# Will this change to a Trainium2 kernel pass its check?

The kernel runs 3 model parts in a row (beit, qwen317, starcoder3) on the 8 cores of one Trainium2 chip. It is written with Tile and Bass and kept as a source tree under src/, which a build step joins into one file. The check builds it, runs it in the instruction-level simulator with the race detector on, and compares the outputs with a reference. The source before the change passes.

## The change

~~~diff
--- a/src/beit/plan.py
+++ b/src/beit/plan.py
@@ -13,7 +13,7 @@
 ]
 FFN = [("fc", (128, 2, KT, 128), BF), ("hid", (128, 2, HID), BF), ("hidT", (128, 2, KH, 128), BF)]
 SEMS = ("c.x0", "c.x1", "c.x2", "c.x3", "c.x4", "c.xo", "c.pb", "l.dv", "l.pl", "l.act", "l.pe", "l.ev", "l.fold", "q.pe", "a.sc", "a.mx", "a.av", "a.dv", "a.t1", "a.me", "a.op", "o.pl")
-FAR = tuple(f"x.s{n}" for n in range(4)) + tuple(f"x.g{n}" for n in range(4)) + ("x.y0",)
+FAR = tuple(f"x.s{n}" for n in range(4)) + tuple(f"x.g{n}" for n in range(4)) + ("x.y0", "x.p0", "x.p1", "x.p2")
 def place(k):
     arena.place(k, WEIGHTS, arena.WA, arena.WB)
     for name, at, limit in (("fr", arena.AGX, arena.RSX), ("bs", arena.RSX, arena.PART)):
--- a/src/common/consts.py
+++ b/src/common/consts.py
@@ -22,7 +22,7 @@
     ident = k["ident"][:].rearrange("p (c t) -> p t c", t=16)
     after(v.tensor_reduce(out=k["same"][:], in_=ident, axis=AX.X, op=ALU.add), k.s["c.pool"], 1).then_inc(dv, 1)
     wide = k["same"][:].unsqueeze(1).to_broadcast([128, 8, 16])
-    after(v.tensor_scalar(out=k["mean8"][:].rearrange("p (c t) -> p c t", t=16), in0=wide, scalar1=0.125, scalar2=None, op0=ALU.mult), dv, FILLED + 1).then_inc(dv, 1)
+    after(v.tensor_scalar(out=k["mean8"][:].rearrange("p (c t) -> p c t", t=16), in0=wide, scalar1=0.125, scalar2=None, op0=ALU.mult), dv, FILLED + 2).then_inc(dv, 1)
 def table(k, func):
     k.act.activation(out=k["tiny"][:, 0:1], in_=k["mhalf"][:, 0:1], func=func)
 def busy(k, count, out):
--- a/src/schedule.py
+++ b/src/schedule.py
@@ -1,6 +1,6 @@
 from src import setup
 from src.beit import down, ln_in, mid, mix, oproj, out, plan as beit, qkv, scores, up
-from src.common import arena, consts, order, stream, vectors
+from src.common import arena, consts, exchange, order, stream, vectors
 from src.common.core import ACTF
 from src.qwen317 import down as q_down, gate_up, ln_in as q_in, mid as q_mid, mix as q_mix, oproj as q_oproj, out as q_out
 from src.qwen317 import plan as qwen, qkv as q_qkv, scores as q_scores, tables
@@ -32,8 +32,14 @@
     setup.later_loads(k)
     first = stream.issue(k, first, qwen.loads_ffn(k, {0: [("a.op", 5), ("x.q1", 16)], 16: [("mm", 17), ("x.qf1", 16)]}), 4)
     stream.issue(k, first, star.loads(k, {0: [("mm", 23)], 26: [("mm", 26)]}), 5)
+    k.pool.memset(k["p"][:, 0, 0, 0:16], 0.0).then_inc(k.s["c.pool"], 0) if False else None
     consts.emit(k)
+    k.dve.memset(k["p"][:, 0, 0, 0:16], 0.0).then_inc(k.s["c.dve"], 1)
+    k.pool.wait_ge(k.s["c.dve"], 9)
+    probe(k, 0)
     beit_qkv(k)
+    k.pool.wait_ge(k.s["q.pe"], 5)
+    probe(k, 2)
     tables.emit(k)
     mid.prepare(k)
     beit_attention(k)
@@ -45,6 +51,10 @@
     for name, count in [("ys", 15), ("hs0", SENDS[0]), ("hs1", SENDS[1])] + [(f"ls{n}", 24 // 5 + (n < 24 % 5)) for n in range(5)]:
         k.pool.wait_ge(k.s[name], 16 * count)
 SENDS = (5, 5)
+def probe(k, n):
+    exchange.gather(k, k["fr2"][:, :, n * 16 : n * 16 + 16], k["p"][:, 0, 0, 0:16], f"x.p{n}", "pp")
+    k.pool.wait_ge(k.s[f"x.p{n}"], 16)
+    k.pool.wait_ge(k.s["pp"], 16 * (n + 1))
 def beit_qkv(k):
     k.pe.wait_ge(k.s["c.dve"], 1)
     consts.busy(k, 12, k.ps[2][:, 512:1024])
@@ -65,6 +75,7 @@
     ln_in.normalize(k, 3)
     ln_in.stats(k, 4)
     ln_in.normalize(k, 4)
+    probe(k, 1)
     ln_in.turn(k, 2)
     ln_in.copy_out(k, 2)
     qkv.matmul(k, 1)
--- a/src/setup.py
+++ b/src/setup.py
@@ -17,7 +17,7 @@
         k.dram[name] = k.nc.dram_tensor(name + "_rows", [tokens, width], BF)
 def semaphores(k):
     order.alloc_far(k, beit.FAR + qwen.FAR + star.FAR)
-    order.alloc(k, order.SHARED + consts.SEMS + vectors.SEMS + beit.SEMS + qwen.SEMS + ("ys", "d.y0", "d.y1", "d.y2c0", "d.y2c1", "d.end"))
+    order.alloc(k, order.SHARED + consts.SEMS + vectors.SEMS + beit.SEMS + qwen.SEMS + ("ys", "pp", "d.y0", "d.y1", "d.y2c0", "d.y2c1", "d.end"))
     stream.alloc(k)
 def first_loads(k):
     vectors.load_columns(k, k.act)
~~~

## Review

The diff adds three gathers named probe that read k["p"] and write k["fr2"], and adds an increment on c.dve. The hunks of src/schedule.py hold the call order. In which order do the engines receive the code around probe 0, probe 1 and probe 2, and what else stands between them?

~~~text
$ cat -n src/schedule.py | sed -n '1,80p'
1	from src import setup
2	from src.beit import down, ln_in, mid, mix, oproj, out, plan as beit, qkv, scores, up
3	from src.common import arena, consts, order, stream, vectors
4	from src.common.core import ACTF
5	from src.qwen317 import down as q_down, gate_up, ln_in as q_in, mid as q_mid, mix as q_mix, oproj as q_oproj, out as q_out
6	from src.qwen317 import plan as qwen, qkv as q_qkv, scores as q_scores, tables
7	from src.starcoder3 import down as s_down, ln_in as s_in, out as s_out, plan as star, up as s_up
8	def run(k):
9	    nc = k.nc
10	    with arena.slab(nc):
11	        setup.place(k)
12	        setup.semaphores(k)
13	        done = {}
14	        with k.tc.tile_critical(name="stack", done=done):
15	            body(k)
16	            order.finish(k, k.s["d.end"])
17	            for name in ("y0", "y1"):
18	                done[(k.s["d." + name], 1)] = [k.dram[name][:, :]]
19	            for j in range(2):
20	                done[(k.s[f"d.y2c{j}"], 1)] = [k[f"y2g{j}"][:]]
21	            done[(k.s["d.end"], 5)] = [t[:] for name, t in k.t.items() if not name.startswith("y2g")] + [p[:] for p in k.ps]
22	        for n, name in enumerate(("y0", "y1")):
23	            nc.sync.dma_start(out=k.outs[n][:, :], in_=k.dram[name][:, :], max_dma_last_dim=2048)
24	        for j in range(2):
25	            nc.sync.dma_start(out=k.outs[2][j * 128 : j * 128 + 128, :], in_=k[f"y2g{j}"][:])
26	def collected(k, name, far, pieces):
27	    k.pool.wait_ge(k.s[far], 16 * pieces)
28	    k.pool.sem_inc(k.s["d." + name], 1)
29	def body(k):
30	    first = setup.first_loads(k)
31	    first = stream.issue(k, first, beit.loads(k)[4:] + qwen.loads(k), 6)
32	    setup.later_loads(k)
33	    first = stream.issue(k, first, qwen.loads_ffn(k, {0: [("a.op", 5), ("x.q1", 16)], 16: [("mm", 17), ("x.qf1", 16)]}), 4)
34	    stream.issue(k, first, star.loads(k, {0: [("mm", 23)], 26: [("mm", 26)]}), 5)
35	    consts.emit(k)
36	    beit_qkv(k)
37	    tables.emit(k)
38	    mid.prepare(k)
39	    beit_attention(k)
40	    beit_ffn(k)
41	    qwen_attention(k)
42	    qwen_ffn(k)
43	    star_layer(k)
44	    collected(k, "y2c1", "x.y2c1", 3)
45	    for name, count in [("ys", 15), ("hs0", SENDS[0]), ("hs1", SENDS[1])] + [(f"ls{n}", 24 // 5 + (n < 24 % 5)) for n in range(5)]:
46	        k.pool.wait_ge(k.s[name], 16 * count)
47	SENDS = (5, 5)
48	def beit_qkv(k):
49	    k.pe.wait_ge(k.s["c.dve"], 1)
50	    consts.busy(k, 12, k.ps[2][:, 512:1024])
51	    consts.means(k)
52	    for i in range(3):
53	        ln_in.stats(k, i)
54	        ln_in.normalize(k, i)
55	    vectors.columns(k)
56	    ln_in.turn(k, 0)
57	    ln_in.biases(k)
58	    ln_in.stats(k, 3)
59	    for kt in range(8):
60	        ln_in.fold(k, kt)
61	    ln_in.copy_out(k, 0)
62	    ln_in.turn(k, 1)
63	    ln_in.copy_out(k, 1)
64	    qkv.matmul(k, 0)
65	    ln_in.normalize(k, 3)
66	    ln_in.stats(k, 4)
67	    ln_in.normalize(k, 4)
68	    ln_in.turn(k, 2)
69	    ln_in.copy_out(k, 2)
70	    qkv.matmul(k, 1)
71	    ln_in.turn(k, 3)
72	    ln_in.copy_out(k, 3)
73	    qkv.matmul(k, 2)
74	    ln_in.turn(k, 4)
75	    ln_in.copy_out(k, 4)
76	    qkv.matmul(k, 3)
77	    qkv.copy_out(k, 1)
78	    qkv.matmul(k, 4)
79	    qkv.copy_out(k, 0)
80	def beit_attention(k):
~~~

The order is shown: consts.emit, then the memset of k["p"] with an increment on c.dve, probe 0, beit_qkv with probe 1 after ln_in.normalize(k, 4), then probe 2 after qkv.copy_out(k, 0). Following the hunk of src/common/consts.py: which instructions increment c.dve, in which emission order, and what are FILLED and the counts that means waits on?

~~~text
$ cat -n src/common/consts.py | sed -n '1,40p'
1	from src.common.core import ALU, AX, BF, F32
2	from src.common.order import after
3	MASKED = -(2.0**100)
4	SEMS = ("c.dve", "c.pool")
5	TABLE = [
6	    ("ident", (128, 128), BF), ("anti", (128, 128), BF), ("mask", (128, 128), BF), ("same", (128, 16), F32), ("mean8", (128, 128), F32),
7	    ("ones", (1, 512), BF), ("mhalf", (128, 4), F32), ("warm", (128, 512), BF), ("tiny", (128, 8), F32),
8	]
9	FILLED = 8
10	def emit(k):
11	    v, g, dv, pl = k.dve, k.pool, k.s["c.dve"], k.s["c.pool"]
12	    for name, value in (("warm", 0.0), ("ident", 0.0), ("anti", 0.0), ("mask", 0.0), ("ones", 1.0), ("mhalf", -0.5)):
13	        v.memset(k[name][:], value).then_inc(dv, 1)
14	    picks = [("ident", ALU.not_equal, 1.0, 0, [[-1, 128]]), ("anti", ALU.not_equal, 1.0, -127, [[1, 128]]), ("mask", ALU.is_ge, MASKED, 0, [[-1, 128]])]
15	    for n, (name, op, fill, base, pattern) in enumerate(picks):
16	        t = k[name][:]
17	        after(g.affine_select(out=t, in_=t, compare_op=op, fill=fill, base=base, pattern=pattern, channel_multiplier=1), dv, n + 2).then_inc(pl, 1)
18	    for h in range(2):
19	        v.memset(k["qz"][h * 64 : h * 64 + 64, 1 - h], 0.0).then_inc(dv, 1)
20	def means(k):
21	    v, dv = k.dve, k.s["c.dve"]
22	    ident = k["ident"][:].rearrange("p (c t) -> p t c", t=16)
23	    after(v.tensor_reduce(out=k["same"][:], in_=ident, axis=AX.X, op=ALU.add), k.s["c.pool"], 1).then_inc(dv, 1)
24	    wide = k["same"][:].unsqueeze(1).to_broadcast([128, 8, 16])
25	    after(v.tensor_scalar(out=k["mean8"][:].rearrange("p (c t) -> p c t", t=16), in0=wide, scalar1=0.125, scalar2=None, op0=ALU.mult), dv, FILLED + 1).then_inc(dv, 1)
26	def table(k, func):
27	    k.act.activation(out=k["tiny"][:, 0:1], in_=k["mhalf"][:, 0:1], func=func)
28	def busy(k, count, out):
29	    for _ in range(count):
30	        k.pe.matmul(out, k["warm"][:, 0:128], k["warm"][:], start=True, stop=True, skip_group_check=True)
~~~

The same hunk moves one wait on c.dve by one count, so every other wait on it matters. Following c.dve from the diff: which lines of src/ name c.dve, FILLED or the tiles fr2 and p, including any wait whose count the added increment could meet early?

~~~text
$ grep -rnE 'c\.dve|FILLED|"fr2"|"p"|f"fr|"pp"|f"x\.p' src
src/schedule.py:49:    k.pe.wait_ge(k.s["c.dve"], 1)
src/common/consts.py:4:SEMS = ("c.dve", "c.pool")
src/common/consts.py:9:FILLED = 8
src/common/consts.py:11:    v, g, dv, pl = k.dve, k.pool, k.s["c.dve"], k.s["c.pool"]
src/common/consts.py:21:    v, dv = k.dve, k.s["c.dve"]
src/common/consts.py:25:    after(v.tensor_scalar(out=k["mean8"][:].rearrange("p (c t) -> p c t", t=16), in0=wide, scalar1=0.125, scalar2=None, op0=ALU.mult), dv, FILLED + 1).then_inc(dv, 1)
src/beit/mix.py:8:    turn.transposes(k, 2 * n + head, k["p"][:, n % 2, head, :], TILES)
src/beit/plan.py:12:    ("psum", (128, 2, HEADS), F32), ("rcp", (128, 2, HEADS), F32), ("mixn", (128, 2, 128), BF), ("mixT", (128, 2, 128), BF), ("nmax", (128, 2, HEADS), F32), ("p", (128, 2, HEADS, T), BF),
src/beit/mid.py:39:    exchange.gather(k, k[f"fr{n}"][:], hs, f"x.g{n}", f"hs{u % 2}")
src/beit/up.py:11:    unfold.emit(k, k["fc"][:, slot], k[f"fr{u}"][:, :, at : at + 128], KT, f"x.g{u}", 16)
src/beit/scores.py:2:from src.common.consts import FILLED
src/beit/scores.py:14:        pe.wait_ge(k.s["c.dve"], FILLED)
src/beit/scores.py:23:    i = k.act.activation(out=k["p"][:, n % 2, head, :], in_=k.ps[head][:, 0:T], func=ACTF.Exp, bias=m, scale=1.0, accum_out=k["psum"][:, n % 2, head : head + 1])
~~~

c.dve counts 6 memsets plus 2 qz memsets, 8 in all; the added memset makes 9 and the tensor_reduce 10, which the new FILLED + 2 equals. "p" has shape (128, 2, HEADS, T), and src/beit/scores.py line 23 writes it. From the plan.py hunk: where are p and fr2 placed, with which neighbours and limits?

~~~text
$ cat -n src/beit/plan.py | sed -n '1,60p'
1	from src.beit.config import HEADS, HID, KH, KT, T, TILES, UNITS
2	from src.common import arena, stream
3	from src.common.core import BF, F32
4	WEIGHTS = [("b_wqkv", (128, 3, KT, 128), BF), ("b_wo", (128, 1024), BF), ("b_wup", (128, KT, HID), BF), ("b_wdn", (128, KH, 1024), BF)]
5	OWNED = [("xo", (128, TILES, 128), BF), ("xb", (128, TILES, 128), F32), ("y0", (128, TILES, 128), BF), ("bl", (128, 128), F32), ("bm", (128, 128), F32)]
6	FIRST = [
7	    ("x", (128, TILES, 1024), BF), ("xn", (128, 2, 1024), BF), ("hc", (128, TILES, KT, 128), BF), ("st12", (128, 2, 12), F32), ("mv2", (128, TILES, 2), F32),
8	    ("ve1", (128, TILES), F32), ("rs1", (128, TILES), F32), ("nm1", (128, TILES), F32), ("bcol", (128, 3), F32), ("bqs", (128, 1), F32),
9	]
10	ATTEND = [
11	    ("v", (128, TILES, 128), BF), ("qz", (128, HEADS, TILES, 128), BF), ("kT", (128, TILES, 128), BF), ("pb", (128, HEADS, 1152), BF), ("pt", (128, HEADS, T), BF),
12	    ("psum", (128, 2, HEADS), F32), ("rcp", (128, 2, HEADS), F32), ("mixn", (128, 2, 128), BF), ("mixT", (128, 2, 128), BF), ("nmax", (128, 2, HEADS), F32), ("p", (128, 2, HEADS, T), BF),
13	]
14	FFN = [("fc", (128, 2, KT, 128), BF), ("hid", (128, 2, HID), BF), ("hidT", (128, 2, KH, 128), BF)]
15	SEMS = ("c.x0", "c.x1", "c.x2", "c.x3", "c.x4", "c.xo", "c.pb", "l.dv", "l.pl", "l.act", "l.pe", "l.ev", "l.fold", "q.pe", "a.sc", "a.mx", "a.av", "a.dv", "a.t1", "a.me", "a.op", "o.pl")
16	FAR = tuple(f"x.s{n}" for n in range(4)) + tuple(f"x.g{n}" for n in range(4)) + ("x.y0",)
17	def place(k):
18	    arena.place(k, WEIGHTS, arena.WA, arena.WB)
19	    for name, at, limit in (("fr", arena.AGX, arena.RSX), ("bs", arena.RSX, arena.PART)):
20	        arena.place(k, [(f"{name}{n}", (128, 8, tiles * 128), BF) for n, (_, tiles) in enumerate(UNITS)], at, limit)
21	    arena.place(k, FIRST + ATTEND, arena.WD, arena.OWN)
22	    arena.place(k, FFN, arena.LIVE, arena.END)
23	def loads(k):
24	    i, out = k.ins, []
25	    for n, name in enumerate(("q", "k", "v")):
26	        out.append((k["b_wqkv"][:, n], i["beit_w_" + name].rearrange("(p k) n -> p k n", k=KT), None))
27	    out.append((k["b_wo"][:], i["beit_w_o"][:, :], None))
28	    up, down = i["beit_w_up"].rearrange("(k p) n -> p k n", p=128), i["beit_w_down"].rearrange("(k p) n -> p k n", p=128)
29	    return out + stream.blocks(k["b_wup"], up, KT, 4, HID) + stream.blocks(k["b_wdn"], down, KH, KH, 1024)
30	W_QKV, W_O, W_UP, W_DN, W_END = range(0, 3), 3, range(4, 8), range(8, 12), 12
~~~

p is placed in FIRST + ATTEND between arena.WD and arena.OWN; fr0 to frN lie in arena.AGX to arena.RSX. Probe 2 reads p[:, 0, 0, 0:16] late, and scores.py line 23 is the activation that writes p[:, n % 2, head]. Following that line: what does the activation wait on for n = 0, and does any of it depend on the pool engine passing probe 2?

~~~text
$ cat -n src/beit/scores.py | sed -n '1,50p'
1	from src.beit.config import ORDER, T
2	from src.common.consts import FILLED
3	from src.common.core import ACTF, ALU, AX
4	from src.common.order import after
5	READ = 2
6	def matmul(k, n, head):
7	    pe, ps, i = k.pe, k.ps[head], ORDER[n]
8	    pe.wait_ge(k.s[f"r{head}"], 2 * (READ + n))
9	    if n == 0:
10	        for p in range(2):
11	            pe.wait_ge(k.s[f"r{p}"], 2 * READ)
12	        pe.wait_ge(k.s["c.pb"], 32)
13	        pe.wait_ge(k.s["c.pool"], 2)
14	        pe.wait_ge(k.s["c.dve"], FILLED)
15	    at, keys = 512 - 128 * i, k["kT"][:].rearrange("p i t -> p (i t)")
16	    for a, b in ((0, 512), (512, T)):
17	        pe.matmul(ps[:, a:b], k["qz"][:, head, i, :], keys[:, a:b], start=True, stop=False)
18	        last = pe.matmul(ps[:, a:b], k["anti"][:], k["pb"][:, head, at + a : at + b], start=False, stop=True)
19	    last.then_inc(k.s["a.sc"], 1)
20	def soft(k, n, head):
21	    s, m = 2 * n + head, k["nmax"][:, n % 2, head : head + 1]
22	    after(k.dve.tensor_reduce(out=m, in_=k.ps[head][:, 0:T], axis=AX.X, op=ALU.max, negate=True), k.s["a.sc"], s + 1).then_inc(k.s["a.mx"], 1)
23	    i = k.act.activation(out=k["p"][:, n % 2, head, :], in_=k.ps[head][:, 0:T], func=ACTF.Exp, bias=m, scale=1.0, accum_out=k["psum"][:, n % 2, head : head + 1])
24	    after(i, k.s["a.mx"], s + 1).then_inc(k.s[f"r{head}"], 2)
25	def done(n):
26	    return 2 * (READ + n + 1)
~~~

scores.py lines 8 to 24 show the exp waiting through a.mx and a.sc on r0, r1, c.pb, c.pool 2 and c.dve; none names x.p2 or pp. Whether code ahead on ACT, DVE or PE waits on pool is open. From src/common/exchange.py: how does gather issue its broadcast, and with which recv and sent semaphores?

~~~text
$ grep -rnE . src/common/exchange.py
1:SCATTER = "R (S t) (c j) -> S (c t) R j"
2:GATHER = "R p f -> S p R f"
3:COLLECT = "R (c t) j -> S (R t) (c j)"
4:FULL = 16
5:def scatter(k, slots, part, recv, sent):
6:    k.pool.remote_dma_broadcast_einops(slots, part, k.s[recv], k.s[sent], rearrange=SCATTER, sizes={"t": 16, "c": 8, "j": 128})
7:def gather(k, every, mine, recv, sent):
8:    k.pool.remote_dma_broadcast_einops(every, mine, k.s[recv], k.s[sent], repeat=GATHER)
9:def collect(k, rows, mine, recv, sent):
10:    k.pool.remote_dma_broadcast_einops(rows, mine, k.s[recv], k.s[sent], repeat=COLLECT, sizes={"t": 16, "c": 8, "j": 128})
~~~

gather passes recv and sent semaphores to a broadcast issued on pool (lines 7 to 8), so each probe reads p by DMA until pp counts. The order of the first exp against probe 2 was not shown by those lines. From qkv.copy_out, just ahead of probe 2: on which engines do the copies run, what do they wait on, and who increments r0, r1 and q.pe?

~~~text
$ cat -n src/beit/qkv.py | sed -n '1,60p'
1	from src.beit.config import DH, KT, SCALE, TILES
2	from src.common.core import ACTF, ALU
3	from src.common.order import after
4	def matmul(k, i):
5	    pe, c = k.pe, slice(i % 2 * 512 + i // 2 * 128, i % 2 * 512 + i // 2 * 128 + 128)
6	    pe.wait_ge(k.s["l.ev"], i + 1)
7	    if i == 0:
8	        pe.wait_ge(k.s["l.fold"], 2 + KT)
9	    for n in range(3):
10	        for kt in range(KT):
11	            w, h = k["b_wqkv"][:, n, kt, :], k["hc"][:, i, kt, :]
12	            lhs, rhs = (w, h) if n < 2 else (h, w)
13	            t = pe.matmul(k.ps[n][:, c], lhs, rhs, start=kt == 0, stop=kt == KT - 1, skip_group_check=True)
14	    t.then_inc(k.s["q.pe"], 1)
15	def copy_out(k, odd):
16	    last = TILES - 1 if not odd else TILES - 2
17	    sel, w = slice(odd, TILES, 2), (TILES - odd + 1) // 2
18	    src = lambda n: k.ps[n][:, odd * 512 : odd * 512 + w * 128].rearrange("p (i t) -> p i t", t=128)
19	    i = k.act.activation(out=k["qz"][0:DH, 0, sel, :], in_=src(0)[0:DH], func=ACTF.Identity, bias=k["bqs"][0:DH, :], scale=SCALE)
20	    after(i, k.s["q.pe"], last + 1).then_inc(k.s["r0"], 1)
21	    i = k.dve.tensor_scalar(out=k["qz"][DH:128, 1, sel, :], in0=src(0)[DH:128], scalar1=SCALE, scalar2=k["bqs"][DH:128, :], op0=ALU.mult, op1=ALU.add)
22	    after(i, k.s["q.pe"], last + 1).then_inc(k.s["r0"], 1)
23	    i = k.dve.tensor_scalar(out=k["kT"][:, sel, :], in0=src(1), scalar1=k["bcol"][:, 1:2], scalar2=None, op0=ALU.add)
24	    after(i, k.s["q.pe"], last + 1).then_inc(k.s["r1"], 2)
25	    after(k.act.copy(out=k["v"][:, sel, :], in_=src(2)), k.s["q.pe"], last + 1).then_inc(k.s["r2"], 2)
~~~

qkv.py lines 19 to 24 give r0 and r1 their counts from ACT and DVE after q.pe 4 (odd tiles) and q.pe 5 (even tiles), and lines 14 and 25 add nothing on pool. So the copies do not wait for probe 2. Body runs tables.emit and mid.prepare next: do ACT, DVE or PE wait there on a count that pool raises behind probe 2?

~~~text
$ cat -n src/qwen317/tables.py | sed -n '1,60p'
1	from src.common.core import ALU
2	from src.qwen317.config import CHUNKS
3	def load(k, queue):
4	    for name in ("cos", "sin"):
5	        queue.dma_start(out=k[name][:], in_=k.ins["qwen317_" + name].rearrange("(c p) d -> p c d", p=128)).then_inc(k.s["n.cs"], 16)
6	def emit(k):
7	    g, rot = k.pool, k.s["n.rot"]
8	    g.wait_ge(k.s["n.cs"], 32)
9	    g.wait_ge(k.s["c.gqk"], 32)
10	    for j in range(CHUNKS):
11	        r1, r2 = (k[r][:, j, :].rearrange("p (h s d) -> p h s d", h=3, s=2) for r in ("rot1", "rot2"))
12	        for heads, at in (((0, 2), 0), ((2, 3), 128)):
13	            n = heads[1] - heads[0]
14	            cos, sin = (k[c][:, j, :].unsqueeze(1).to_broadcast([128, n, 64]) for c in ("cos", "sin"))
15	            for s in range(2):
16	                gain = lambda half: k["gqk"][:, at + half * 64 : at + half * 64 + 64].unsqueeze(1).to_broadcast([128, n, 64])
17	                g.tensor_tensor(out=r1[:, slice(*heads), s, :], in0=gain(s), in1=cos, op=ALU.mult).then_inc(rot, 1)
18	                g.tensor_tensor(out=r2[:, slice(*heads), s, :], in0=gain(1 - s), in1=sin, op=ALU.mult).then_inc(rot, 1)
19	        g.wait_ge(rot, 9 * j + 8)
20	        g.tensor_scalar(out=r2[:, :, 0, :], in0=r2[:, :, 0, :], scalar1=-1.0, scalar2=None, op0=ALU.mult).then_inc(rot, 1)
~~~

tables.py lines 6 to 20 issue pool instructions only, so no wait of ACT, DVE or PE stands there. The question stays open for mid.prepare, which body issues next; src/beit/mid.py also holds the later gather into fr (line 39). What does prepare issue, on which engines, and does it hold back any engine ahead of the first exp?

~~~text
$ cat -n src/beit/mid.py | sed -n '1,60p'
1	from src.beit.config import EPS, UNITS
2	from src.common import exchange, norms
3	from src.common.core import ALU
4	from src.common.norms import STEPS
5	from src.common.order import after
6	from src.common.vectors import BEIT, gain
7	def prepare(k):
8	    g = k.pool
9	    g.wait_ge(k.s["c.vec"], 16 * BEIT)
10	    g.tensor_tensor(out=k["bl"][:], in0=gain(k, "beit_b_o"), in1=gain(k, "beit_ls_a"), op=ALU.mult).then_inc(k.s["o.pl"], 1)
11	    g.tensor_tensor(out=k["bm"][:], in0=gain(k, "beit_b_down"), in1=gain(k, "beit_ls_m"), op=ALU.mult).then_inc(k.s["o.pl"], 1)
12	    g.wait_ge(k.s["c.xo"], 128)
13	    g.wait_ge(k.s["o.pl"], 2)
14	    g.tensor_tensor(out=k["xb"][:], in0=k["xo"][:], in1=wide(k["bl"], 5), op=ALU.add).then_inc(k.s["o.pl"], 1)
15	def wide(t, tiles):
16	    return t[:].unsqueeze(1).to_broadcast([128, tiles, 128])
17	def tiles_of(k, name, n):
18	    first, tiles = UNITS[n]
19	    return k[name][:, first : first + tiles, :]
20	def total(k, n, u):
21	    v, dv, x2, tiles = k.dve, k.s["ow.dv"], tiles_of(k, "xb", n), UNITS[n][1]
22	    w = 128 * tiles
23	    norms.total(k, u, k[f"bs{n}"], w, f"x.s{n}", tiles)
24	    if n == 0:
25	        v.wait_ge(k.s["o.pl"], 3)
26	    tmp, ps = (t.rearrange("p (i j) -> p i j", i=tiles) for t in (k["tmp"][:, 0:w], k.ps[3][:, 512 : 512 + w]))
27	    ls = gain(k, "beit_ls_a").unsqueeze(1).to_broadcast([128, tiles, 128])
28	    after(v.tensor_tensor(out=tmp, in0=ps, in1=ls, op=ALU.mult), k.s["ow.pe"], 3 * u + 1).then_inc(dv, 1)
29	    after(v.tensor_tensor(out=x2, in0=tmp, in1=x2, op=ALU.add), dv, STEPS * u + 1).then_inc(dv, 1)
30	    norms.ln_stats(k, u, rows(x2), (0,))
31	def rows(x):
32	    return [x[:, i, :] for i in range(x.shape[1])]
33	def mean(k, n, u):
34	    norms.ln_mean(k, u, UNITS[n][1], EPS)
35	    norms.ln_rows(k, u, rows(tiles_of(k, "xb", n)), (0,), "beit_g_m", "beit_b_m")
36	def gather(k, n, u, sends):
37	    hs = norms.flip(k, u, UNITS[n][1], sends)
38	    k.pool.wait_ge(k.s["ow.dv"], STEPS * (u + 1))
39	    exchange.gather(k, k[f"fr{n}"][:], hs, f"x.g{n}", f"hs{u % 2}")
40	    xb = tiles_of(k, "xb", n)
41	    k.pool.tensor_tensor(out=xb, in0=xb, in1=wide(k["bm"], UNITS[n][1]), op=ALU.add).then_inc(k.s["o.pl"], 1)
~~~

mid.py lines 8 to 14 issue on pool alone, so prepare holds back no other engine ahead of the first exp. The remaining place for a wait on a count that pool raises behind probe 2 is what beit_attention puts ahead of scores.soft. From schedule.py line 80 on: what does it issue before the first soft, and does any of those wait on a pool count?

~~~text
$ cat -n src/schedule.py | sed -n '80,125p'
80	def beit_attention(k):
81	    for head in range(2):
82	        scores.matmul(k, 0, head)
83	        scores.soft(k, 0, head)
84	    for n in range(5):
85	        if n < 4:
86	            scores.matmul(k, n + 1, 0)
87	        if n:
88	            mix.flip(k, n - 1)
89	        if n < 4:
90	            scores.soft(k, n + 1, 0)
91	        if n == 3:
92	            mid.mean(k, 0, 0)
93	        mix.turn_head(k, n, 0)
94	        if n:
95	            oproj.emit(k, n - 1)
96	        if n == 4:
97	            mid.mean(k, 1, 1)
98	        mix.turn_head(k, n, 1)
99	        if n < 4:
100	            scores.matmul(k, n + 1, 1)
101	            scores.soft(k, n + 1, 1)
102	        if n == 2:
103	            mid.total(k, 0, 0)
104	        if n == 3:
105	            mid.gather(k, 0, 0, 0)
106	        mix.emit(k, n)
107	        if n == 3:
108	            mid.total(k, 1, 1)
109	    consts.table(k, ACTF.Gelu_apprx_tanh)
110	    mid.gather(k, 1, 1, 0)
111	def beit_ffn(k):
112	    up.emit(k, 0, 0, 0)
113	    mix.flip(k, 4)
114	    oproj.emit(k, 4)
115	    up.turn_hidden(k, 0, 0, 10)
116	    mid.total(k, 2, 2)
117	    down.emit(k, 0, 1, 10, 5)
118	    up.emit(k, 1, 2, 1)
119	    mid.mean(k, 2, 2)
120	    up.turn_hidden(k, 1, 2, 11)
121	    mid.gather(k, 2, 2, 1)
122	    down.emit(k, 1, 3, 11, 6)
123	    hand_over(k, 0, 3)
124	    q_in.mean(k, 0, 3)
125	    q_in.gather(k, 0, 3, 1)
~~~

schedule.py lines 81 to 83 issue matmul(0, 0) and soft(0, 0) directly; the one pool count waited for there is c.pool 2, which consts.emit raises ahead of probe 0, and no wait on x.p2 or pp stands between; the exp and probe 2's read stay unordered on the lines read. Still open is the memory: fr2 in arena.AGX and p in arena.WD. From plan.py lines 19 to 22: which regions overlap these in src/common/arena.py?

~~~text
$ cat -n src/common/arena.py | sed -n '1,60p'
1	from concourse import mybir
2	from src.common.core import BF, F32
3	KIB = 1024
4	CONST = 16512
5	WA = CONST + 17 * KIB
6	WB = WA + 24 * KIB
7	WC = WB + 24 * KIB
8	WD = WC + 12 * KIB
9	OWN = WD + 48 * KIB
10	AGX = OWN + 15 * KIB
11	RSX = AGX + 18 * KIB
12	PART = RSX + 16 * KIB
13	LIVE = PART + 10 * KIB
14	END = CONST + 207 * KIB + 512
15	def size(shape, dtype):
16	    n = 4 if dtype == F32 else 2
17	    for d in shape[1:]:
18	        n *= d
19	    return n
20	def place(k, table, at, limit):
21	    for name, shape, dtype in table:
22	        k.t[name] = k.nc.alloc_sbuf_tensor_at(name, list(shape), dtype, offset=at)
23	        at += -(-size(shape, dtype) // 32) * 32
24	        assert at <= limit, (name, at, limit)
25	    return at
26	def banks(k):
27	    k.ps = [k.nc.alloc_psum_tensor(f"pair{p}", [128, 1024], F32) for p in range(4)]
28	def turn_bank(k, n):
29	    return k.ps[3][:].bitcast(BF)[:, 0:n]
30	def own_bank(k, a, b):
31	    return k.ps[3][:, 512 + a : 512 + b]
32	def own_rows(k, a, b):
33	    return k.ps[3][:].bitcast(BF)[:, 1024 + a : 1024 + b]
34	def slab(nc):
35	    return nc.sbuf_tensor("arena", [128, END - CONST], mybir.dt.uint8)
~~~

arena.py lines 5 to 14 give AGX to RSX 18 KiB and WD to OWN 48 KiB, disjoint; place asserts the limit at line 24. Other tables may still occupy fr2's region, and the added names need semaphores. From those names: which lines of src/ place in AGX or WD, and how do alloc and alloc_far obtain semaphores and limit them?

~~~text
$ grep -rnE 'arena\.(AGX|RSX|WD|OWN)|def alloc|alloc_sem|semaphore\(|assert.*sem|alloc_far' src
src/starcoder3/plan.py:7:    arena.place(k, [("s_wup1", (128, KT - SPLIT, HID), BF)], arena.WC, arena.WD)
src/starcoder3/plan.py:8:    arena.place(k, [(f"s_wdn{h}", (128, KH, 1024), BF) for h in range(3)], arena.WD, arena.OWN)
src/starcoder3/plan.py:9:    arena.place(k, [(f"sr{j}", (128, 8, 384), BF) for j in range(CHUNKS)], arena.AGX, arena.RSX)
src/starcoder3/plan.py:10:    arena.place(k, [(f"ss{j}", (128, 8, 384), BF) for j in range(CHUNKS)], arena.RSX + 4 * arena.KIB, arena.PART)
src/qwen317/plan.py:15:    arena.place(k, ATTEND, arena.WC, arena.WD)
src/qwen317/plan.py:17:    arena.place(k, [(f"q_w{n}{half}", (128, KT, HALF), BF) for half in range(2) for n in "gu"], arena.WD, arena.OWN)
src/qwen317/plan.py:21:    arena.place(k, [("qp", (128, CHUNKS, HEADS, 256), BF)], arena.RSX + 14 * arena.KIB, arena.PART)
src/qwen317/plan.py:22:    arena.place(k, [(f"qr{j}", (128, 8, 256), BF) for j in range(CHUNKS)], arena.AGX + 10 * arena.KIB, arena.RSX)
src/qwen317/plan.py:24:        arena.place(k, [(f"qs{j}", (128, 8, 256), BF)], arena.RSX + at * arena.KIB, arena.PART)
src/common/stream.py:2:def alloc(k):
src/common/stream.py:4:        k.s[f"w{r}"] = k.tc.alloc_semaphore(f"w{r}")
src/common/order.py:5:def alloc(k, names):
src/common/order.py:7:        k.s[n] = k.tc.alloc_semaphore(n.replace(".", "_"))
src/common/order.py:8:def alloc_far(k, names):
src/common/order.py:10:        k.s[n] = k.tc.alloc_semaphore(n.replace(".", "_"), fresh=True)
src/beit/plan.py:19:    for name, at, limit in (("fr", arena.AGX, arena.RSX), ("bs", arena.RSX, arena.PART)):
src/beit/plan.py:21:    arena.place(k, FIRST + ATTEND, arena.WD, arena.OWN)
src/setup.py:10:    arena.place(k, beit.OWNED + qwen.OWNED + norms.TABLE, arena.OWN, arena.AGX)
src/setup.py:19:    order.alloc_far(k, beit.FAR + qwen.FAR + star.FAR)
~~~

AGX also holds qr and sr tiles and WD later weights, all of later layers by name; order.py lines 7 and 10 allocate through tc.alloc_semaphore, and no limit was shown. The strongest hazard is decided by lines read: nothing orders probe 2's read of p before the first exp. Does the check report that race?

## Verdict

1. The change adds three broadcasts on pool that read p[:, 0, 0, 0:16] and write slices of fr2, one more c.dve increment, and FILLED + 2 in means.
2. c.dve: consts.py lines 12 to 19 give 6 + 2 = 8, the new memset gives 9, the tensor_reduce 10. FILLED + 2 = 10 therefore still covers same. scores.py line 14 needs 8, which the qz memsets still supply.
3. Probe 0 reads p after pool waits for c.dve 9, so the memset is ordered before it. Pool waits for pp after each probe, which holds back later pool work.
4. Memory: p lies in WD to OWN, fr2 in AGX to RSX (arena.py lines 8 to 11). The ranges are disjoint. Other tenants of AGX are qr and sr; their first accesses and the semaphore limit were not read, so both stay open, with low weight.
5. Main risk: before the change, no DMA read p here. Probe 2 starts once q.pe reaches 5. The first exp writes p[:, 0, 0, :] on ACT (scores.py line 23) after a.mx 1, from DVE after a.sc 1, from PE after r0, r1, c.pb, c.pool 2 and c.dve 8. r0 and r1 come from ACT and DVE, in part after q.pe 4 and in full after the same q.pe 5 (qkv.py lines 19 to 24).
6. tables.emit and mid.prepare issue on pool alone, and schedule.py lines 81 to 83 add no wait on x.p2 or pp. No wait of ACT names x.p2 or pp. The read and the write are unordered: a data race.

Forecast: data race.

## The check

~~~text
tile_stack_beit_qwen317_starcoder3.py: 44 modules, 1318 lines
E   concourse.bass_interp.WorkerRaceCondition: Worker process crashed during simulation: 1 (exit code 1), 2 (exit code 1), 3 (exit code 1), 4 (exit code 1), 5 (exit code 1), 6 (exit code 1), 7 (exit code 1), 8 (exit code 1)
E   Worker 1 raised bass_rust.RaceCondition: Single-core race (core 0)
E   WRITE(timed_kernel/p_167) without proper synchronization with prior op READ(timed_kernel/p_167) that updates pp to 32, but this WRITE only waited on pp >= 16. The prior op reads the source of core 0's remote-DMA group 1: 1 of 8 directions arrived; core 0 semaphore 111: arrival value 2, this WRITE is ordered after 0 (semaphore values counted in increments since the start of the program).
E   Prior Instruction I-596 :  PL RemoteDMABroadcastHostgenTriggerAnt out=[dt.bfloat16@timed_kernel/fr2_141_set+16:[[2048, 128], [256, 8], [1, 16]]] in=[dt.bfloat16@timed_kernel/p_167_set:[[2560, 128], [1, 16]]] contiguous_bytes=32 remote_sem=111 remote_sem_name=x_p1 local_sem_update=SyncUpdate(sync_type='semaphore', id=185, ant_name='pp', update_mode='sem-add-imm', update_value=16, update_reg=None) src_stride_d=0 src_stride_i=262144 src_stride_j=0 dst_stride_s=512 dst_stride_i=262144 dst_stride_j=0 dim_i=128 dim_j=1 dst_shared=False cce=0 cce_dtype=0 replica_group_size=8 port_peer_only=False  layer=timed_kernel
E   Current Instruction I-786 : ACT Activation out=[dt.bfloat16@timed_kernel/p_167_set:[[2560, 128], [1, 640]], dt.float32@timed_kernel/psum_162_set:[[4, 128], [1, 1]]] in=[dt.float32@pair0_set:[[1024, 128], [1, 640]], dt.float32@timed_kernel/nmax_166_set:[[4, 128], [1, 1]], 1, 0] func=ActivationFunctionType.Exp  update:S[r0]+=2 layer=timed_kernel
E   Prior READ AP: PhysicalAccessPattern(ap=[[2560, 128], [1, 16]], offset=0, dtype=dt.bfloat16, dynamic_ap_info=None, memref='timed_kernel/p_167', memsetref='timed_kernel/p_167_set', shape_register=None, bass_ap=None)
E   Current WRITE AP: PhysicalAccessPattern(ap=[[2560, 128], [1, 640]], offset=0, dtype=dt.bfloat16, dynamic_ap_info=None, memref='timed_kernel/p_167', memsetref='timed_kernel/p_167_set', shape_register=None, bass_ap=None)
E   Shadow view of prior READ:43
E   Shadow view of current WRITE:335
E   Prior Instruction Traceback:
E     File "test_sim_stack_beit_qwen317_starcoder3.py", line 1161, in test_tile_stack_beit_qwen317_starcoder3
E       _rtest()
E     File "test_sim_stack_beit_qwen317_starcoder3.py", line 867, in test_tile_stack_beit_qwen317_starcoder3
E       _ret = tile_stack_beit_qwen317_starcoder3_kernel(tc, ins, outs)
E     File "src/main.py:12, in tile_stack_beit_qwen317_starcoder3_kernel
E       schedule__run(common_core__Core(tc, ins, outs))
E     File "src/schedule.py:15, in schedule__run
E       schedule__body(k)
E     File "src/schedule.py:40, in schedule__body
E       schedule__beit_qkv(k)
E     File "src/schedule.py:78, in schedule__beit_qkv
E       schedule__probe(k, 1)
E     File "src/schedule.py:55, in schedule__probe
E       common_exchange__gather(k, k["fr2"][:, :, n * 16 : n * 16 + 16], k["p"][:, 0, 0, 0:16], f"x.p{n}", "pp")
E     File "src/common/exchange.py:8, in common_exchange__gather
E       k.pool.remote_dma_broadcast_einops(every, mine, k.s[recv], k.s[sent], repeat=common_exchange__GATHER)
E     File "concourse/bass.py", line 830, in remote_dma_broadcast_einops
E   Current Instruction Traceback:
E     File "test_sim_stack_beit_qwen317_starcoder3.py", line 1161, in test_tile_stack_beit_qwen317_starcoder3
E       _rtest()
E     File "test_sim_stack_beit_qwen317_starcoder3.py", line 867, in test_tile_stack_beit_qwen317_starcoder3
E       _ret = tile_stack_beit_qwen317_starcoder3_kernel(tc, ins, outs)
E     File "src/main.py:12, in tile_stack_beit_qwen317_starcoder3_kernel
E       schedule__run(common_core__Core(tc, ins, outs))
E     File "src/schedule.py:15, in schedule__run
E       schedule__body(k)
E     File "src/schedule.py:45, in schedule__body
E       schedule__beit_attention(k)
E     File "src/schedule.py:94, in schedule__beit_attention
...
E     File "src/beit/scores.py:23, in beit_scores__soft
E       i = k.act.activation(out=k["p"][:, n % 2, head, :], in_=k.ps[head][:, 0:beit_config__T], func=common_core__ACTF.Exp, bias=m, scale=1.0, accum_out=k["psum"][:, n % 2, head : head + 1])
E   caused by RuntimeError: in instruction I-786: OpDebugInfo(OpDebugInfoData { op_name: None, tensorizer_id: None, filename: Some("tile_stack_beit_qwen317_starcoder3.py"), lineno: Some(624), bass_funcname: Some("beit_scores__soft"), kernel_name: Some("test_tile_stack_beit_qwen317_starcoder3:timed_kernel"), 
E   (The other workers' errors are in this exception's `raised`, and on stderr.)
1 failed
~~~

## Finding the cause

The message names the first exp on ACT as a write against probe 1's read of p, updating pp to 32, with only pp 16 ordered; the forecast named probe 2, and pp 16 shows probe 1 open already. From that message: do other workers in check.log report the same pair, or other tensors and semaphores?

~~~text
$ grep -rnE 'raised|WRITE\(|READ\(|only waited|without proper' check.log
574:E   Worker 1 raised bass_rust.RaceCondition: Single-core race (core 0)
575:E   WRITE(timed_kernel/p_167) without proper synchronization with prior op READ(timed_kernel/p_167) that updates pp to 32, but this WRITE only waited on pp >= 16. The prior op reads the source of core 0's remote-DMA group 1: 1 of 8 directions arrived; core 0 semaphore 111: arrival value 2, this WRITE is ordered aft
623:E   (The other workers' errors are in this exception's `raised`, and on stderr.)
~~~

The message orders the exp behind pp 16 but not 32, so some pool work between probe 0 and probe 1 likely feeds other engines. From the calls ln_in.stats and ln_in.normalize in schedule.py: which lines in src/beit/ln_in.py run on pool, and what do they increment for ACT, DVE or PE?

~~~text
$ cat -n src/beit/ln_in.py | sed -n '1,60p'
1	import concourse.bass as bass
2	from src.beit.config import EPS, KT, SCALE, TILES
3	from src.beit.plan import W_QKV
4	from src.common import stream
5	from src.common.core import ACTF, ALU, BF
6	from src.common.order import after
7	def load(k, queue, tiles):
8	    for i in tiles:
9	        queue.dma_start(out=k["x"][:, i, :], in_=k.ins["beit_x"][i * 128 : i * 128 + 128, :]).then_inc(k.s[f"c.x{i}"], 16)
10	def load_owned(k, queue):
11	    pid = queue.partition_id()
12	    x = k.ins["beit_x"].rearrange("(i t) (c j) -> c t i j", i=TILES, c=8)
13	    for c in range(8):
14	        queue.dma_start(out=k["xo"][c * 16 : c * 16 + 16, :, :], in_=x[c, bass.ds(pid * 16, 16), :, :]).then_inc(k.s["c.xo"], 16)
15	def stats(k, i):
16	    v, g, dv, pl, d = k.dve, k.pool, k.s["l.dv"], k.s["l.pl"], 4 * i
17	    st = k["st12"][:, i % 2, :]
18	    for n in range(2):
19	        after(v.bn_stats(out=st[:, n * 6 : n * 6 + 6], in_=k["x"][:, i, n * 512 : n * 512 + 512]), k.s[f"c.x{i}"], 16).then_inc(dv, 1)
20	    after(v.bn_aggr(out=k["mv2"][:, i, :], in_=st), dv, d + 2).then_inc(dv, 1)
21	    after(v.tensor_scalar(out=k["ve1"][:, i : i + 1], in0=k["mv2"][:, i, 1:2], scalar1=EPS, scalar2=None, op0=ALU.add), dv, d + 3).then_inc(dv, 1)
22	    nm, rs = k["nm1"][:, i : i + 1], k["rs1"][:, i : i + 1]
23	    after(g.tensor_scalar(out=nm, in0=k["mv2"][:, i, 0:1], scalar1=-1.0, scalar2=None, op0=ALU.mult), dv, d + 3).then_inc(pl, 1)
24	    after(g.tensor_tensor(out=rs, in0=k["ve1"][:, i : i + 1], in1=k["mhalf"][:, 0:1], op=ALU.pow), dv, d + 4).then_inc(pl, 1)
25	    after(g.tensor_tensor(out=nm, in0=nm, in1=rs, op=ALU.mult), pl, 3 * i + 2).then_inc(pl, 1)
26	def normalize(k, i):
27	    if i >= 2:
28	        k.act.wait_ge(k.s["l.pe"], i - 1)
29	    a = k.act.activation(out=k["xn"][:, i % 2, :], in_=k["x"][:, i, :], func=ACTF.Identity, bias=k["nm1"][:, i : i + 1], scale=k["rs1"][:, i : i + 1])
30	    after(a, k.s["l.pl"], 3 * i + 3).then_inc(k.s["l.act"], 1)
31	def turn(k, i):
32	    k.pe.wait_ge(k.s["l.act"], i + 1)
33	    if i >= 2:
34	        k.pe.wait_ge(k.s["l.ev"], i - 1)
35	    if i == 1:
36	        k.pe.wait_ge(k.s["l.fold"], 2)
37	    out = k.ps[3][:].bitcast(BF)[:, (i % 2) * 1024 : (i % 2) * 1024 + 1024]
38	    for kt in range(KT):
39	        t = k.pe.transpose(out[:, kt * 128 : kt * 128 + 128], k["xn"][:, i % 2, kt : 1024 : KT], k["ident"][:])
40	    t.then_inc(k.s["l.pe"], 1)
41	def copy_out(k, i):
42	    out = k.ps[3][:].bitcast(BF)[:, (i % 2) * 1024 : (i % 2) * 1024 + 1024]
43	    dst = k["hc"][:, i].rearrange("p k t -> p (k t)")
44	    eng, copy = (k.act, k.act.copy) if i == 3 else (k.dve, k.dve.tensor_copy)
45	    eng.wait_ge(k.s["l.ev"], i)
46	    after(copy(out=dst, in_=out), k.s["l.pe"], i + 1).then_inc(k.s["l.ev"], 1)
47	def biases(k):
48	    pe = k.pe
49	    pe.wait_ge(k.s["c.ga"], 32)
50	    for load in W_QKV:
51	        stream.need(k, load)
52	    pe.wait_ge(k.s["c.row"], 48)
53	    for n, row in enumerate(("row_beit_b_q", "row_beit_b_k", "row_beit_b_v")):
54	        out = k.ps[3][:, 512 + n : 513 + n]
55	        for kt in range(KT):
56	            pe.matmul(out, k["b_wqkv"][:, n, kt, :], k["gab"][:, 8 + kt : 9 + kt], start=kt == 0, stop=False, skip_group_check=True)
57	        i = pe.matmul(out, k[row][:], k["ones"][:, 0:1], start=False, stop=True, skip_group_check=True)
58	    i.then_inc(k.s["l.fold"], 1)
59	    k.dve.wait_ge(k.s["l.fold"], 1)
60	    k.dve.tensor_scalar(out=k["bqs"][:], in0=k.ps[3][:, 512:513], scalar1=SCALE, scalar2=None, op0=ALU.mult)
~~~

ln_in.py lines 23 to 30 explain pp 16: l.pl increments on pool behind probe 0 feed ACT; nothing later behind probe 1 does. The log prints the pair of accesses for worker 1 alone. The existing gathers also read a source by DMA: which lines wait on a sent semaphore such as hs, ls or ys, and on which engine, before the source is rewritten?

~~~text
$ grep -rnE 'hs\{|"hs|ls\{|"ys"|sends' src
src/starcoder3/ln_in.py:9:def gather(k, j, u, sends):
src/starcoder3/ln_in.py:10:    rows = norms.flip(k, u, 3, sends)
src/starcoder3/ln_in.py:12:    exchange.gather(k, k[f"sr{j}"][:], rows, f"x.s3g{j}", f"hs{u % 2}")
src/starcoder3/out.py:18:    exchange.collect(k, k[f"y2g{j}"][:, h * 1024 : h * 1024 + 1024], k["y2"][:, j, c], f"x.y2c{j}", "ys")
src/qwen317/ln_in.py:12:def gather(k, j, u, sends):
src/qwen317/ln_in.py:13:    rows = norms.flip(k, u, 2, sends)
src/qwen317/ln_in.py:15:    exchange.gather(k, k[f"qr{j}"][:], rows, f"x.q{j}", f"hs{u % 2}")
src/qwen317/mid.py:15:def gather(k, j, u, sends):
src/qwen317/mid.py:16:    rows = norms.flip(k, u, 2, sends)
src/qwen317/mid.py:18:    exchange.gather(k, k[f"qr{j}"][:], rows, f"x.qf{j}", f"hs{u % 2}")
src/qwen317/out.py:12:        exchange.collect(k, k.dram["y1"][j * 128 : j * 128 + 128, h * 1024 : h * 1024 + 1024], k["y1"][:, j, h * 128 : h * 128 + 128], "x.y1", "ys")
src/schedule.py:51:    for name, count in [("ys", 15), ("hs0", SENDS[0]), ("hs1", SENDS[1])] + [(f"ls{n}", 24 // 5 + (n < 24 % 5)) for n in range(5)]:
src/common/parts.py:8:            eng.wait_ge(k.s[f"ls{q % PARTS}"], 16 * (q // PARTS))
src/common/parts.py:13:    exchange.scatter(k, slots, k["part"][:, q % PARTS, :], recv, f"ls{q % PARTS}")
src/common/order.py:4:SHARED = RING + ("mm", "tp", "tb", "uf", "ow.pe", "ow.dv", "ow.pl") + tuple(f"ls{n}" for n in range(PARTS)) + ("hs0", "hs1")
src/common/norms.py:7:         ("rstd", (128, 3), F32), ("xa", (128, 384), F32), ("rows", (128, 384), BF), ("tmp", (128, 384), F32), ("hs", (128, 2, 384), BF)]
src/common/norms.py:71:def flip(k, u, blocks, sends):
src/common/norms.py:77:    if sends:
src/common/norms.py:78:        k.dve.wait_ge(k.s[f"hs{u % 2}"], 16 * sends)
src/common/norms.py:79:    after(k.dve.tensor_copy(out=k["hs"][:, u % 2, 0:w], in_=arena.own_rows(k, 0, w)), k.s["ow.pe"], 3 * u + 3).then_inc(k.s["ow.dv"], 1)
src/common/norms.py:80:    return k["hs"][:, u % 2, 0:w]
src/beit/mid.py:36:def gather(k, n, u, sends):
src/beit/mid.py:37:    hs = norms.flip(k, u, UNITS[n][1], sends)
src/beit/mid.py:39:    exchange.gather(k, k[f"fr{n}"][:], hs, f"x.g{n}", f"hs{u % 2}")
src/beit/out.py:25:        exchange.collect(k, k.dram["y0"][i * 128 : i * 128 + 128, :], k["y0"][:, i, :], "x.y0", "ys")
src/setup.py:20:    order.alloc(k, order.SHARED + consts.SEMS + vectors.SEMS + beit.SEMS + qwen.SEMS + ("ys", "pp", "d.y0", "d.y1", "d.y2c0", "d.y2c1", "d.end"))
~~~

The repair orders the reads of p before the exp; fr2 also carries probe writes from other cores. From plan.py line 20: how wide are the fr tiles by UNITS, and what are T, TILES and HEADS?

~~~text
$ grep -rnE = src/beit/config.py
1:T, D, HEADS, DH, HID = 640, 1024, 2, 64, 512
2:TILES = 5
3:KT, KH = 8, 4
4:EPS = 1e-6
5:SCALE = 0.125
6:ORDER = (3, 4, 0, 1, 2)
7:UNITS = ((3, 1), (4, 1), (0, 2), (2, 1))
8:PLACE = ((0, 0), (1, 0), (2, 0), (2, 1), (3, 0))
~~~

src/beit/up.py line 11 unfolds the fr tiles after x.g. From that line: in src/common/unfold.py, which engine reads fr2 and what does it wait on?

~~~text
$ cat -n src/common/unfold.py | sed -n '1,40p'
1	from src.common.core import CORES
2	from src.common.order import after
3	def emit(k, dst, every, blocks, recv, count):
4	    src = every.rearrange("p r (k t) -> p k r t", k=blocks)
5	    i = k.dve.tensor_copy(out=dst.rearrange("p k (r t) -> p k r t", r=CORES), in_=src)
6	    after(i, k.s[recv], count).then_inc(k.s["uf"], 1)
~~~

norms.py lines 77 to 79 show the existing form: the engine that rewrites a broadcast source first waits on its sent semaphore. config.py gives fr2 two tiles, 256 columns, wide enough for 48; unfold.py lines 5 to 6 read on DVE after x.g2. Does the same wait on pp, put on ACT ahead of the first exp, remove the reported race?

The message names ACT's first exp (scores.py line 23) as a write of p that is unordered with probe 1's broadcast read of p, which raises pp to 32, while only pp 16 is ordered before the write. The probe calls added in src/schedule.py start these reads on pool, and probe waits for pp on pool alone. The l.pl increments that feed ACT come through ln_in.py lines 23 to 30, and the last set is issued by stats(k, 4), behind probe 0 but ahead of probe 1. tables.emit and mid.prepare stay on pool. The exp therefore waits for a.mx and the scores chain, but for neither the second nor the third probe. Probe 2, which raises pp to 48, has the same gap although the message stops at probe 1.

~~~diff
--- a/src/schedule.py
+++ b/src/schedule.py
@@ -89,6 +89,7 @@
     qkv.matmul(k, 4)
     qkv.copy_out(k, 0)
 def beit_attention(k):
+    k.act.wait_ge(k.s["pp"], 48)
     for head in range(2):
         scores.matmul(k, 0, head)
         scores.soft(k, 0, head)
~~~

The check likely passes: ACT waits for all three sends, 3 times 16, before any exp writes p. A deadlock is unlikely, since probe 2 needs q.pe 5 and the arrivals, and the ACT work that leads to q.pe 5 stands ahead of the new wait.

~~~text
tile_stack_beit_qwen317_starcoder3.py: 44 modules, 1319 lines
Relative error of output 0 in the simulator: 3.385e-03
Relative error of output 1 in the simulator: 4.868e-03
Relative error of output 2 in the simulator: 5.447e-03
1 passed
~~~

## Why

In src/schedule.py each probe broadcasts p[:, 0, 0, 0:16] and then waits for pp on pool. The first exp on ACT (src/beit/scores.py, line 23) overwrites those bytes. The check stopped with RaceCondition: the exp was ordered after pp 16, but probe 1's read raises pp to 32. The printed lines give a path for pp 16: ACT waits for l.pl (src/beit/ln_in.py, lines 23 to 30), last raised on pool by stats(k, 4), behind probe 0 but ahead of probe 1. With k.act.wait_ge on pp at 48 ahead of the first exp, the check passed; the runs do not isolate probe 2.

In these runs ACT's rewrite of a broadcast source raced while it was ordered after the first send alone, and passed once ACT itself waited for all three.

Read before the verdict: src/schedule.py:1-80, src/common/consts.py:1-40, src/beit/plan.py:1-60, src/beit/scores.py:1-50, src/beit/qkv.py:1-60, src/qwen317/tables.py:1-60, src/beit/mid.py:1-60, src/schedule.py:80-125, src/common/arena.py:1-60.
